# Will this change to a Trainium2 kernel pass its check?

The kernel runs 3 model parts in a row (jina, sd15, granite350) on the 8 cores of one Trainium2 chip. It is written with Tile and Bass and kept as a source tree under src/, which a build step joins into one file. The check builds it, runs it in the instruction-level simulator with the race detector on, and compares the outputs with a reference. The source before the change passes.

## The change

~~~diff
--- a/src/jina/run.py
+++ b/src/jina/run.py
@@ -122,8 +122,6 @@
     send(k, port["sx"], HALF, first.moves_rows(k))
     finish.residual(k, 2, row[2].ready)
     proj.turned(k, 2, row[2])
-    for t in (1, 2):
-        finish.biased(k, t, gone)
     ffn.gated(k, 1)
     more(memory)
     freed = last(k)
--- a/src/sd15/run.py
+++ b/src/sd15/run.py
@@ -14,7 +14,9 @@
     v = sattend.values(k, (gathered, *s.w_in["wv"]))
     k.stream.hold(port["sv"].gone())
     sloads.take(k, ("wup", "wdown"))
-    qkv.diagonals(k, freed)
+    for t in (1, 2):
+        finish.biased(k, t, attended)
+    qkv.diagonals(k, (*freed, *j.res_in[1:]))
     sloads.spread(k, "g_c", "b_c")
     keys.rotation(k)
     turn = lambda lane, *which: lambda: keys.turn(k, attended, lane, *which)
~~~

## Review

The diff moves the loop of finish.biased for t in 1 and 2 out of src/jina/run.py into src/sd15/run.py, with attended in place of gone, and adds j.res_in[1:] to the waits of qkv.diagonals. This look at src/jina/run.py asks what gone is, what follows the removed lines, and what freed covers.

~~~text
$ cat -n src/jina/run.py | sed -n '75,150p'
75	    gloads.cache(k, "k", (1, 2), gone)
76	    gloads.turns(k, gone)
77	    proj.turned(k, 0, row[0])
78	    proj.moments(k, row[1])
79	    proj.root(k, row[1])
80	    apart = {t: proj.norm_apart(k, t, row, lane) for t, lane in ((1, k.pool), (2, k.dve))}
81	    more = lambda stage, n=1: [next(stage, None) for _ in range(n)]
82	    raising = ffn.up(k)
83	    more(raising, 2)
84	    more(apart[1])
85	    more(raising, 2)
86	    j.gm_in, j.bm_in, j.bd_in = (consts.spread_row(k, out, j.w_in[n]) for n, out in (("g_m", j.jg_m), ("b_m", j.jb_m), ("b_down", j.jb_d)))
87	    sloads.spread(k, "g_a", "b_a")
88	    more(apart[1], 2)
89	    finish.biased(k, 0, gone)
90	    more(raising, 3)
91	    more(ffn.down(k, 0), 3)
92	    finish.residual(k, 1, row[1].ready)
93	    k.stream.hold(port["js0"].gone())
94	    sloads.take(k, ("wgate",))
95	    gloads.cache(k, "k", (3,), gone)
96	    sloads.take(k, ("g_c", "b_c", "g_m", "b_m"))
97	    sloads.biases(k)
98	    row[2] = proj.project(k, 2, k.acc.take(k.pe))
99	    proj.moments(k, row[2])
100	    proj.root(k, row[2])
101	    proj.turned(k, 1, row[1], (k.act, k.act))
102	    memory = sattend.memory(k)
103	    more(memory)
104	    own, one, two = finish.rows(k, (0,), (j.jy0,)), ffn.up_apart(k, 1), ffn.up_apart(k, 2)
105	    more(own)
106	    more(one)
107	    more(own)
108	    more(apart[2])
109	    more(own)
110	    more(one, 2)
111	    more(own, 2)
112	    normed = first.normed(k, j.y_in)
113	    more(normed, 2)
114	    more(apart[2])
115	    more(one)
116	    more(normed)
117	    more(apart[2])
118	    more(normed)
119	    projected = last(k)
120	    more(normed)
121	    more(one, 2)
122	    send(k, port["sx"], HALF, first.moves_rows(k))
123	    finish.residual(k, 2, row[2].ready)
124	    proj.turned(k, 2, row[2])
125	    for t in (1, 2):
126	        finish.biased(k, t, gone)
127	    ffn.gated(k, 1)
128	    more(memory)
129	    freed = last(k)
130	    k.nc.scalar.preload_act_table_set(EXP)
131	    w(6)()
132	    return gone, projected, freed, two
~~~

The first hunk shows the removed loop sat between proj.turned and ffn.gated in src/jina/run.py. This look at src/sd15/run.py, the file of the second hunk, asks what attended and freed are there and what stands before and after the new loop.

~~~text
$ cat -n src/sd15/run.py | sed -n '1,60p'
1	from src.common import norm
2	from src.common.exchange import HALF, ONE, send
3	from src.common.steps import EXP, GELU, hands, last, steps
4	from src.granite import keys, loads as gloads, qkv
5	from src.jina import ffn as jffn, finish
6	from src.sd15 import attend as sattend, ffn as sffn, first, loads as sloads, output
7	def sd15(k, attended, projected, freed, raising):
8	    j, s, port, w = k.j, k.s, k.port, hands(k)
9	    more = lambda n: [next(raising, None) for _ in range(n)]
10	    here = port["sh"].here()
11	    gathered = first.gathered(k, here)
12	    kT = sattend.keys(k, (here, *s.w_in["wk"]))
13	    qT = sattend.queries(k, s.swq, lambda c: s.hT[:, :, c, :], (here, *s.w_in["wq"]))
14	    v = sattend.values(k, (gathered, *s.w_in["wv"]))
15	    k.stream.hold(port["sv"].gone())
16	    sloads.take(k, ("wup", "wdown"))
17	    qkv.diagonals(k, freed)
18	    sloads.spread(k, "g_c", "b_c")
19	    keys.rotation(k)
20	    turn = lambda lane, *which: lambda: keys.turn(k, attended, lane, *which)
21	    low = jffn.down(k, 1)
22	    blocks = (s.skT, s.sv, kT, v), (s.skTo, s.svo, port["sk"].here(), port["sv"].here())
23	    steps(sattend.attend(k, port["srm"], blocks, qT, s.smix, s.srm), None, lambda: (k.nc.scalar.preload_act_table_set(GELU), more(2)))
24	    send(k, port["y0"], ONE, finish.moves_rows(k, 0, j.jy0), (port["srm"].here(),))
25	    sloads.spread(k, "g_m", "b_m")
26	    k.stream.hold(port["srm"].gone())
27	    gloads.cache(k, "k", range(4, 8), attended)
28	    sloads.take(k, ("wco",))
29	    gloads.cache(k, "v", (0, 1), projected)
30	    steps(output.output(k, port["srm"], s.srm, s.swo, "sd15_b_o", s.sx, (s.sg_c, [s.gc_in]), (s.sb_c, [s.bc_in]), (port["sx"].here(), s.w_in["wo"], s.w_in["b_o"]), norm.inverse_root_by_pool),
31	          lambda: qkv.prepare(k, 0, 1, 2), None, lambda: more(4))
32	    k.nc.scalar.preload_act_table_set(EXP)
33	    jffn.gated(k, 2)
34	    raised = ((k.pe.sem, k.pe.n),)
35	    qT = sattend.queries(k, s.swcq, lambda c: s.shT[:, c, :].rearrange("p (q r) -> p q r", q=4), (*s.hT_in, s.w_in["wcq"]))
36	    w(3)()
37	    steps(sattend.attend(k, port["src"], [(s.skTm, s.svm, s.mem_in, s.mem_in)], qT, s.smixc, s.src), None, lambda: (next(low), next(low)))
38	    k.stream.hold(port["src"].gone())
39	    gloads.cache(k, "v", (2, 3), projected)
40	    gloads.ffn(k, "gate", raised)
41	    gloads.cache(k, "v", (4, 5, 6), projected)
42	    last_low = jffn.down(k, 2)
43	    steps(output.output(k, port["src"], s.src, s.swco, "sd15_b_co", s.sx2, (s.sg_m, [s.gm_in]), (s.sb_m, [s.bm_in]), (s.x2_in, s.w_in["wco"], s.w_in["b_co"]), norm.inverse_root),
44	          lambda: (next(low), qkv.prepare(k, 3, 4)), None, None, lambda: (k.nc.scalar.preload_act_table_set(GELU), next(last_low), next(last_low), next(last_low), turn(k.act, 0)()))
45	    parted = (j.downed,)
46	    crossed = last(k)
47	    keys.clear_queries(k, crossed)
48	    steps(sffn.up(k), None, turn(k.dve, 1), turn(k.act, 2), None, turn(k.dve, 3))
49	    k.nc.scalar.preload_act_table_set(EXP)
50	    sffn.down(k)
51	    k.stream.hold(port["srs"].gone())
52	    gloads.ffn(k, "up", raised)
53	    ground = last(k)
54	    qkv.double(k)
55	    own = finish.rows(k, (1, 2), [j.jy12[:, i] for i in range(2)])
56	    next(own)
57	    next(own)
58	    turn(k.dve, 4)()
59	    sffn.turned(k, port["srs"].here())
60	    sffn.roots(k)
~~~

Both hunks call finish.biased. This look at src/jina/finish.py, the likely home of that name because src/jina/run.py uses it, asks which tiles biased reads and writes, which engine issues it, and which waits its third argument becomes.

~~~text
$ cat -n src/jina/finish.py | sed -n '1,60p'
1	from src.common import norm
2	from src.common.base import ALU
3	from src.common.exchange import SELF, send
4	from src.jina.config import EPS, first
5	BLOCK = 192
6	CUTS = tuple((c, a, b, lo) for c in range(4) for a, b, lo in ((0, 160, 160 * c), (160, 192, 640 + 32 * c)))
7	def residual(k, t, ready):
8	    j = k.j
9	    def moves(me):
10	        q = me // 2
11	        return [(me, j.jx1[32 * q : 32 * q + 32, t, lo : lo + b - a], j.jxr[32 * c : 32 * c + 32, t, a:b], 1) for c, a, b, lo in CUTS]
12	    send(k, k.port[f"xr{t}"], SELF, moves, ready)
13	def biased(k, t, after):
14	    j = k.j
15	    k.pool.wait(k.port[f"xr{t}"].here(), j.bd_in, *after)
16	    j.res_in[t] = k.pool.mark(k.nc.gpsimd.tensor_tensor(out=j.jxrb[:, t], in0=j.jxr[:, t], in1=j.jb_d, op=ALU.add))
17	def rows(k, ts, outs):
18	    j, nc = k.j, k.nc
19	    acc = k.acc.take(k.pe)
20	    k.pe.wait(*(k.port[f"js{t}"].here() for t in ts), k.consts_in)
21	    for i, t in enumerate(ts):
22	        for c, a, b, lo in CUTS:
23	            mm = nc.tensor.matmul(acc.ap[32 * c : 32 * c + 32, 0, BLOCK * i + a : BLOCK * i + b], lhsT=k.stack4, rhs=j.jrs[:, t, lo : lo + b - a], start=True, stop=True)
24	    done = k.pe.mark(mm)
25	    yield
26	    sts = [k.ln_ring.take(k.dve, k.act) for _ in ts]
27	    parts = [(acc.ap[:, 0, BLOCK * i : BLOCK * i + BLOCK],) * 2 + (0, BLOCK) for i in range(len(ts))]
28	    ticks = []
29	    for t, st, (v, *_) in zip(ts, sts, parts):
30	        k.dve.wait(done, j.res_in[t])
31	        ticks.append(norm.block_stats(k, st.ap, v, k.dve.mark(nc.vector.tensor_tensor(out=v, in0=v, in1=j.jxrb[:, t], op=ALU.add))))
32	    yield
33	    done = [norm.block_sums(k, st.ap, tick, acc.ap[:, 1, 2 * i : 2 * i + 2]) for i, (st, tick) in enumerate(zip(sts, ticks))][-1]
34	    yield
35	    k.dve.wait(j.gm_in, j.bm_in)
36	    roots = [norm.inverse_root_by_pool(k, st.ap, norm.block_moments(k, st.ap, acc.ap[:, 1, 2 * i : 2 * i + 2], done), 128, EPS, -1.0) for i, st in enumerate(sts)]
37	    ticks = [norm.centered(k, [part], st.ap, j.jg_m, 128) for part, st in zip(parts, sts)]
38	    yield
39	    for out, part, st, *ready in zip(outs, parts, sts, ticks, roots):
40	        j.y_in, = norm.scaled(k, out, [part], st.ap, ready, j.jb_m, 128)
41	        st.free = (j.y_in,)
42	    acc.free = (j.y_in,)
43	    yield
44	def moves_rows(k, t, out):
45	    def of(me):
46	        at = first(me % 2, t) + 32 * (me // 2)
47	        return [(0, out[32 * c : 32 * c + 32, a:b], k.y0[at : at + 32, lo : lo + b - a], 1) for c, a, b, lo in CUTS]
48	    return of
~~~

biased runs on the Pool queue, waits for port xr{t}, bd_in and after, adds jxr and jb_d, and writes jxrb; rows reads it after res_in. Those lines do not show placement. Following these names from src/jina/finish.py: where are they and gone, freed and attended placed or set?

~~~text
$ grep -rnE 'jxr|jb_d|bd_in|res_in|diagonals|attended|"xr|\bdiag' src
src/schedule.py:10:PORTS = "xr0 xr1 xr2 jm0 jm1 jm2 js0 js1 js2 y0 y00 sh sk sv sx srm src srs y1 gx gr grm grs y2".split()
src/jina/plan.py:20:    ("ffn", "jxr", [128, 3, 192], BF), ("tail", "jxrb", [128, 3, 192], F32), ("keep", "jb_d", [128, 192], BF),
src/jina/plan.py:29:    j.res_in = [None] * 3
src/jina/run.py:13:    consts.clear_rows(k, j.jg_a, j.jb_a, j.jg_m, j.jb_m, j.jb_d, s.sg_a, s.sb_a, s.sg_c, s.sb_c, s.sg_m, s.sb_m)
src/jina/run.py:59:    attended = last(k)
src/jina/run.py:70:    gone = attended + tuple(port[f"jm{t}"].gone() for t in range(3))
src/jina/run.py:86:    j.gm_in, j.bm_in, j.bd_in = (consts.spread_row(k, out, j.w_in[n]) for n, out in (("g_m", j.jg_m), ("b_m", j.jb_m), ("b_down", j.jb_d)))
src/jina/finish.py:11:        return [(me, j.jx1[32 * q : 32 * q + 32, t, lo : lo + b - a], j.jxr[32 * c : 32 * c + 32, t, a:b], 1) for c, a, b, lo in CUTS]
src/jina/finish.py:12:    send(k, k.port[f"xr{t}"], SELF, moves, ready)
src/jina/finish.py:15:    k.pool.wait(k.port[f"xr{t}"].here(), j.bd_in, *after)
src/jina/finish.py:16:    j.res_in[t] = k.pool.mark(k.nc.gpsimd.tensor_tensor(out=j.jxrb[:, t], in0=j.jxr[:, t], in1=j.jb_d, op=ALU.add))
src/jina/finish.py:30:        k.dve.wait(done, j.res_in[t])
src/jina/finish.py:31:        ticks.append(norm.block_stats(k, st.ap, v, k.dve.mark(nc.vector.tensor_tensor(out=v, in0=v, in1=j.jxrb[:, t], op=ALU.add))))
src/jina/loads.py:44:    for n, out in (("g_m", j.jg_m), ("b_m", j.jb_m), ("b_down", j.jb_d)):
src/sd15/run.py:7:def sd15(k, attended, projected, freed, raising):
src/sd15/run.py:17:    qkv.diagonals(k, freed)
src/sd15/run.py:20:    turn = lambda lane, *which: lambda: keys.turn(k, attended, lane, *which)
src/sd15/run.py:27:    gloads.cache(k, "k", range(4, 8), attended)
src/granite/qkv.py:15:def diagonals(k, after):
src/granite/qkv.py:20:    g.diag_in = k.pool.mark(inst)
src/granite/qkv.py:28:        k.pe.wait(g.diag_in, *g.in_["qkv"])
src/granite/qkv.py:29:        k.dve.wait(k.pe.mark(product(k, mm.ap[:, :384], [(g.gdiag[:, i, :], g.gwqkv[:, i, :]) for i in ((c, c + XT) if c < 3 else (c,))])), g.rot_in, g.diag_in)
~~~

src/sd15/run.py passes freed to qkv.diagonals, and the change adds res_in of tiles 1 and 2 to it. The import on line 4 there points to src/granite/qkv.py: what does diagonals write, on which engine, and does it use the waits on each write?

~~~text
$ cat -n src/granite/qkv.py | sed -n '1,60p'
1	from concourse import bass
2	from src.common.base import ACTF, ALU
3	from src.common.blocks import copy, product
4	from src.common.consts import column
5	from src.granite.config import D, E, EPS, HN, KT, N, S, SCALE, XT
6	def inverse_rms(k, st, parts, tick, n):
7	    nc = k.nc
8	    k.act.wait(tick)
9	    for i, (ap, scratch) in enumerate(parts):
10	        inst = nc.scalar.activation(out=scratch, in_=ap, func=ACTF.Square, accum_out=st[:n, i : i + 1])
11	    k.dve.wait(k.act.mark(inst))
12	    k.act.wait(k.dve.mark(nc.vector.scalar_tensor_tensor(out=st[:n, 13:14], in0=st[:n, 0:1], scalar=2.0, in1=st[:n, 1:2], op0=ALU.mult, op1=ALU.add)))
13	    k.act.then(nc.scalar.activation(out=st[:n, 14:15], in_=st[:n, 13:14], func=ACTF.Ln, scale=1.0 / D, bias=EPS))
14	    return k.act.mark(nc.scalar.activation(out=st[:n, 15:16], in_=st[:n, 14:15], func=ACTF.Exp, scale=-0.5))
15	def diagonals(k, after):
16	    g = k.g
17	    k.pool.wait(k.cols_in, k.ident_in, *after)
18	    for i in range(KT):
19	        inst = k.nc.gpsimd.tensor_scalar(out=g.gdiag[:, i, :], in0=k.ident, scalar1=column(k, "granite350_g_a", i), scalar2=None, op0=ALU.mult)
20	    g.diag_in = k.pool.mark(inst)
21	def prepare(k, *which):
22	    nc, g = k.nc, k.g
23	    t1, t2 = g.gtmp[:, 0], g.gtmp[:, 1]
24	    heads = lambda ap: ap.rearrange("p (n e) -> p n e", n=HN)
25	    halves = lambda ap: ap.rearrange("p (n t e) -> p n t e", n=HN, t=2)
26	    for c in which:
27	        mm = k.mm.take(k.pe)
28	        k.pe.wait(g.diag_in, *g.in_["qkv"])
29	        k.dve.wait(k.pe.mark(product(k, mm.ap[:, :384], [(g.gdiag[:, i, :], g.gwqkv[:, i, :]) for i in ((c, c + XT) if c < 3 else (c,))])), g.rot_in, g.diag_in)
30	        w = mm.ap[:, 0:320]
31	        nc.vector.tensor_copy(out=g.gwv[:, c, :], in_=mm.ap[:, 320:384])
32	        nc.vector.tensor_tensor(out=heads(t1), in0=heads(w), in1=g.grot[:, 0].rearrange("p t e -> p (t e)").unsqueeze(1).to_broadcast([128, HN, E]), op=ALU.mult)
33	        for t in range(2):
34	            inst = nc.vector.tensor_tensor(out=halves(t2)[:, :, t, :], in0=halves(w)[:, :, 1 - t, :], in1=g.grot[:, 1, t, :].unsqueeze(1).to_broadcast([128, HN, 32]), op=ALU.mult)
35	        mm.free = (k.dve.then(inst),)
36	        g.turned_in = k.dve.then(nc.vector.tensor_tensor(out=g.gwr[:, c, :, 0:E], in0=heads(t1), in1=heads(t2), op=ALU.add))
37	def double(k):
38	    g = k.g
39	    k.dve.wait(g.turned_in)
40	    g.ready = copy(k, k.dve, g.gwr[:, :, :, E : 2 * E], g.gwr[:, :, :, 0:E])
41	def project(k, arrived):
42	    nc, g = k.nc, k.g
43	    mm = k.mm.take(k.pe)
44	    k.pe.wait(g.ready, arrived)
45	    for n in range(HN):
46	        done = product(k, mm.ap[:, N * n : N * n + N].rearrange("p (q s) -> p q s", q=4), [(g.gwr[:, c, n, :], g.gxT[:, :, c, :]) for c in range(XT)])
47	    done = k.pe.mark(done)
48	    k.dve.wait(arrived)
49	    g.xc_in = k.dve.mark(nc.vector.tensor_copy(out=g.gxc.rearrange("p c (q s) -> p q c s", q=4), in_=g.gxT))
50	    yield
51	    g.new_in = []
52	    for par, lane in enumerate((k.act, k.dve)):
53	        lo = E * par
54	        rows = g.gqb[lo : lo + E].rearrange("p t i c -> p (t i c)")
55	        dst = bass.AP(tensor=rows.tensor, offset=rows.offset + 4 * par, ap=[list(rows.ap[0]), [2048, 2], [136, 16], [1, 4]])
56	        src = mm.ap[lo : lo + E, 0:256].rearrange("p (h t i w) -> p t i h w", h=4, t=2, w=2)[:, :, :, :, par]
57	        key = mm.ap[lo : lo + E, 256:320].rearrange("p (i w) -> p i w", w=2)[:, :, par : par + 1]
58	        lane.wait(done, g.clear_in)
59	        for t in range(2):
60	            one = bass.AP(tensor=dst.tensor, offset=dst.offset + 2048 * t, ap=[list(dst.ap[0]), [136, 16], [1, 4]])
~~~

The grep put jxr in region ffn, jxrb in tail and jb_d in keep at src/jina/plan.py line 20; diagonals writes gdiag on Pool after its waits. Following line 20: how long do those regions live, and which other tiles share them?

~~~text
$ cat -n src/jina/plan.py | sed -n '1,60p'
1	from src.common.base import BF, F32
2	from src.common.order import Ring, split
3	from src.jina.config import D, FM, KT, OWN, T
4	PLAN = (
5	    ("first", "jrm", [128, 3, 6, 128], BF), ("keep", "jrs", [128, 3, D], BF),
6	    ("short", "jx_other", [128, 3, D], BF), ("short", "jxT", [128, KT, T], BF),
7	    ("short", "jwq", [128, KT, 192], BF), ("short", "jwk", [128, KT, 192], BF), ("short", "jwv", [128, KT, 192], BF),
8	    ("att", "jkT", [128, 2, T], BF), ("att", "jqT", [128, 2, OWN], BF), ("att", "jv", [128, 6, 192], BF),
9	    ("att", "jposk", [128, T], F32), ("att", "jposq", [128, 3], F32), ("att", "jslope", [128, 4], BF), ("att", "jslopef", [128, 4], F32),
10	    ("att", "jgap", [128, 3, T], F32), ("att", "jbias", [128, 3, T], F32), ("att", "js", [128, 2, T], F32),
11	    ("att", "jp", [128, 2, T], BF), ("att", "jpT", [128, 2, 6, 128], BF), ("att", "jst", [128, 4, 4], F32),
12	    ("att", "jmix", [128, 2, 192], BF), ("att", "jmab", [128, 3, 128], BF), ("att", "jmc", [64, 3, 128], BF),
13	    ("pro", "jx", [128, 3, D], BF), ("pro", "jwo", [128, 6, D], BF), ("pro", "jg_a", [128, D], BF), ("pro", "jb_a", [128, D], BF),
14	    ("ffn", "jwgate", [128, KT, 128 * FM], BF), ("ffn", "jwup", [128, KT, 128 * FM], BF), ("ffn", "jwdown", [128, FM, D], BF),
15	    ("ffn", "jg_m", [128, 192], BF), ("ffn", "jb_m", [128, 192], BF),
16	    ("ffn", "jx1", [128, 3, D], BF), ("ffn", "jpart", [128, 3, D], BF), ("ffn", "jy0", [128, 192], BF), ("ffn", "jy12", [128, 2, 192], BF),
17	    ("ffn", "jx1T2", [128, KT, 128], BF), ("ffn", "jhid1", [128, FM, 128], BF), ("ffn", "jhid2", [128, FM, 128], BF), ("ffn", "jgel2", [128, FM, 128], BF),
18	    ("ffn", "jx1T0", [128, KT, 128], BF), ("ffn", "jx1T1", [128, KT, 128], BF), ("ffn", "jhid0", [128, FM, 128], BF), ("ffn", "jg", [128, 4, 128], F32),
19	    ("ffn", "jgel1", [128, FM, 128], BF),
20	    ("ffn", "jxr", [128, 3, 192], BF), ("tail", "jxrb", [128, 3, 192], F32), ("keep", "jb_d", [128, 192], BF),
21	)
22	def rings(k):
23	    j = k.j
24	    j.bias, j.s, j.p, j.pT = (Ring(j, n, split(c)) for n, c in (("jbias", 3), ("js", 2), ("jp", 2), ("jpT", 2)))
25	    j.st, j.gact = Ring(j, "jst", split(4)), Ring(j, "jg", split(4))
26	    j.mix, j.gap = Ring(j, "jmix", split(2)), Ring(j, "jgap", split(3))
27	    j.xT_in, j.x1T_in, j.hid_in = [None] * 6, [None] * 3, [None] * 3
28	    j.k_in, j.q_in = {}, {}
29	    j.res_in = [None] * 3
~~~

gdiag of src/granite/qkv.py line 19 is written after the waits that the change extends, and jxr and jxrb were placed by region names. This look asks where the regions ffn, tail and keep, gdiag, and the placing code stand in src/.

~~~text
$ grep -rnE '"tail"|"ffn"|gdiag|[Aa]rena|\("keep"' src
src/schedule.py:3:from src.common.arena import Arena
src/schedule.py:14:        k.arena = Arena(k, stack)
src/schedule.py:16:            k.arena.fill(space, plan)
src/schedule.py:17:        k.arena.banks(k)
src/schedule.py:23:            k.arena.rows(k, i, outs[i].shape)
src/common/section.py:12:    k.arena.named()
src/common/section.py:17:        done[fin, len(k.lanes)] = k.arena.named()
src/common/arena.py:10:    "ffn": (89024, 54336),
src/common/arena.py:13:    "last": (24320, 4608), "tail": (68608, 3520),
src/common/arena.py:19:class Arena:
src/common/arena.py:23:        stack.enter_context(k.nc.sbuf_tensor("arena", [128, SIZE // 4], F32))
src/common/consts.py:5:    ("keep", "zero", [128, 256], BF), ("keep", "ident", [128, 128], BF), ("keep", "quarter", [128, 128], BF),
src/common/consts.py:6:    ("keep", "ones", [128, 128], BF), ("keep", "ones4", [128, 128], BF),
src/common/consts.py:7:    ("keep", "stack4", [128, 32], BF), ("keep", "odd4", [128, 16], BF), ("keep", "odd16", [128, 64], BF), ("keep", "stack16", [64, 16], BF),
src/common/consts.py:8:    ("keep", "spread", [64, 2, 128], BF), ("keep", "flat", [128, 128], BF), ("keep", "cols", [128, 128], F32),
src/common/consts.py:9:    ("keep", "brow0", [128, 768], BF), ("keep", "brow1", [128, 640], BF),
src/common/consts.py:10:    ("keep", "ln", [128, 4, 16], F32), ("keep", "mhalf", [128, 1], F32), ("keep", "blocks", [128, 128], F32),
src/jina/plan.py:5:    ("first", "jrm", [128, 3, 6, 128], BF), ("keep", "jrs", [128, 3, D], BF),
src/jina/plan.py:14:    ("ffn", "jwgate", [128, KT, 128 * FM], BF), ("ffn", "jwup", [128, KT, 128 * FM], BF), ("ffn", "jwdown", [128, FM, D], BF),
src/jina/plan.py:15:    ("ffn", "jg_m", [128, 192], BF), ("ffn", "jb_m", [128, 192], BF),
src/jina/plan.py:16:    ("ffn", "jx1", [128, 3, D], BF), ("ffn", "jpart", [128, 3, D], BF), ("ffn", "jy0", [128, 192], BF), ("ffn", "jy12", [128, 2, 192], BF),
src/jina/plan.py:17:    ("ffn", "jx1T2", [128, KT, 128], BF), ("ffn", "jhid1", [128, FM, 128], BF), ("ffn", "jhid2", [128, FM, 128], BF), ("ffn", "jgel2", [128, FM, 128], BF),
src/jina/plan.py:18:    ("ffn", "jx1T0", [128, KT, 128], BF), ("ffn", "jx1T1", [128, KT, 128], BF), ("ffn", "jhid0", [128, FM, 128], BF), ("ffn", "jg", [128, 4, 128], F32),
src/jina/plan.py:19:    ("ffn", "jgel1", [128, FM, 128], BF),
src/jina/plan.py:20:    ("ffn", "jxr", [128, 3, 192], BF), ("tail", "jxrb", [128, 3, 192], F32), ("keep", "jb_d", [128, 192], BF),
src/sd15/plan.py:6:    ("keep", "hT", [128, 4, KT, 32], BF), ("keep", "skTo", [E, HEADS, 128], BF), ("keep", "svo", [128, W], BF), ("keep", "sx", [128, D], BF),
src/sd15/plan.py:7:    ("keep", "srm", [128, KT, 128], BF), ("keep", "src", [128, KT, 128], BF), ("keep", "srs", [128, D], BF),
src/build.py:3:The modules import each other as usual, by full path: "from src.common.arena import place", "from src.common import arena".
src/granite/plan.py:5:    ("keep", "gxT", [128, 4, XT, 16], BF), ("keep", "groot", [128, 2], F32), ("keep", "grm", [128, KT, N], BF), ("keep", "grs", [128, 4, 2, N], BF),
src/granite/plan.py:18:    ("gffn", "gwr", [128, XT, HN, 2 * E], BF), ("gffn", "gwv", [128, XT, E], BF), ("gffn", "gdiag", [128, KT, 128], BF),
src/granite/qkv.py:19:        inst = k.nc.gpsimd.tensor_scalar(out=g.gdiag[:, i, :], in0=k.ident, scalar1=column(k, "granite350_g_a", i), scalar2=None, op0=ALU.mult)
src/granite/qkv.py:29:        k.dve.wait(k.pe.mark(product(k, mm.ap[:, :384], [(g.gdiag[:, i, :], g.gwqkv[:, i, :]) for i in ((c, c + XT) if c < 3 else (c,))])), g.rot_in, g.diag_in)
~~~

The plan puts jxr in ffn, jxrb in tail, gdiag in gffn; src/common/arena.py lines 10 and 13 give offsets for ffn and tail. Following those lines: what are the offset of gffn and the other spaces, do tail or ffn overlap another space, and what is stacked in order?

~~~text
$ cat -n src/common/arena.py | sed -n '1,70p'
1	from contextlib import ExitStack
2	from concourse import mybir
3	from src.common.base import BF, F32, Space
4	from src.common.order import Ring
5	ZONES = {
6	    "keep": (0, 24320),
7	    "first": (24320, 4608),
8	    "att": (28928, 43200),
9	    "pro": (72128, 16896),
10	    "ffn": (89024, 54336),
11	    "short": (143360, 20736),
12	    "sd": (164096, 47104),
13	    "last": (24320, 4608), "tail": (68608, 3520),
14	    "gcache": (28928, 39680), "gval": (72128, 16896), "gffn": (89024, 54336),
15	    "sact": (143360, 13824), "sfirst": (157184, 6912), "slate": (157184, 6912),
16	    "gturn": (164096, 16512), "gact": (180608, 11200), "gout": (191808, 19200),
17	}
18	SIZE = 212736
19	class Arena:
20	    def __init__(self, k, stack: ExitStack):
21	        self.nc, self.tensors, self.dram = k.nc, [], []
22	        self.base = -(-k.nc.sbuf_base // 32) * 32
23	        stack.enter_context(k.nc.sbuf_tensor("arena", [128, SIZE // 4], F32))
24	        self.used = {z: 0 for z in ZONES}
25	        self.psum = stack.enter_context(k.nc.psum_tensor("banks", [128, 8, 512], F32))
26	        k.tensors["psum"] = self.psum
27	    def place(self, space, zone, name, shape, dtype):
28	        first, size = ZONES[zone]
29	        at = self.used[zone]
30	        n = mybir.dt.size(dtype)
31	        for d in shape[1:]:
32	            n *= d
33	        self.used[zone] = at + -(-n // 32) * 32
34	        assert self.used[zone] <= size, f"zone {zone} is full at {name}: {self.used[zone]}"
35	        t = self.nc.alloc_sbuf_tensor_at(name, list(shape), dtype, offset=self.base + first + at)
36	        self.tensors.append(t)
37	        space.tensors[name] = t
38	    def fill(self, space, plan):
39	        for zone, name, shape, dtype in plan:
40	            if name is None:
41	                self.used[zone] += shape
42	            else:
43	                self.place(space, zone, name, shape, dtype)
44	    def named(self):
45	        names, Space.named = Space.named, set()
46	        return [t[:] for t in [*self.tensors, self.psum, *self.dram] if t.name in names]
47	    def rows(self, k, i, shape):
48	        t = self.nc.dram_tensor(f"rows_{i}", list(shape), BF)
49	        self.dram.append(t)
50	        k.tensors[f"y{i}"] = t
51	    def banks(self, k):
52	        one = Ring(k, "psum", lambda p: [p[:, i, :] for i in range(4)])
53	        k.tr, k.mm = one.part(0, 1), one.part(2, 3)
54	        k.acc = Ring(k, "psum", lambda p: [p[:, 4:6, :], p[:, 6:8, :]])
~~~

The grep put gdiag in space gffn at src/granite/plan.py line 18, with gwr and gwv before it. This look at that file asks which tiles precede gdiag in its space, and which granite tiles lie in spaces that could cover jxr or jxrb.

~~~text
$ cat -n src/granite/plan.py | sed -n '1,45p'
1	from src.common.base import BF, F32
2	from src.common.order import Ring, split
3	from src.granite.config import B, D, E, FM, HN, KT, N, PAIRS, S, XT
4	PLAN = (
5	    ("keep", "gxT", [128, 4, XT, 16], BF), ("keep", "groot", [128, 2], F32), ("keep", "grm", [128, KT, N], BF), ("keep", "grs", [128, 4, 2, N], BF),
6	    ("gcache", "gkc", [128, PAIRS, 2, 2 * E], BF), ("gval", "gvc", [128, PAIRS, 2, 2 * E], BF),
7	    ("gcache", "gcs", [128, 2, 32], BF), ("gcache", "grot", [128, 2, 2, 32], F32), ("gcache", "gwqkv", [128, KT, 384], BF),
8	    ("gcache", "gkT", [128, PAIRS, S + 2], BF),
9	    ("gact", "gqb", [128, 2, 16, 128], BF), ("gact", "gxc", [128, XT, N], BF), ("gact", "gvn", [N, E], BF), ("gact", "gvx", [128, 2, 128], BF),
10	    ("gact", "gst", [128, 2, 8], F32), ("gact", "gp", [128, 2, S + 2], BF),
11	    ("gturn", "gpT", [128, 2, 2, 128], BF), ("gturn", "gdn", [128, 2, 128], BF),
12	    ("gturn", "gmix", [128, 2, N], BF), ("gturn", "gact", [128, 2, 128], F32), ("gturn", "ghid", [128, FM, N], BF),
13	    ("gturn", "gx2", [128, KT, N], F32), ("gturn", "gsq", [128, KT, N], BF), ("gturn", "groots", [128, 2, N], F32), ("gturn", "gh2T", [128, KT, N], BF),
14	    ("gturn", "gpart", [128, KT, N], BF), ("gturn", "gy", [N, 256], BF),
15	    ("gout", "gwo", [128, KT, D], BF),
16	    ("gffn", "gwgate", [128, KT, 128 * FM], BF), ("gffn", "gwup", [128, KT, 128 * FM], BF), ("gffn", None, 2048, None),
17	    ("gffn", "gwdown", [128, FM, D], BF), ("gffn", None, 18304, None),
18	    ("gffn", "gwr", [128, XT, HN, 2 * E], BF), ("gffn", "gwv", [128, XT, E], BF), ("gffn", "gdiag", [128, KT, 128], BF),
19	    ("last", "gyall", [B, D], BF), ("last", "gtmp", [128, 2, 320], F32),
20	)
21	def rings(k):
22	    g = k.g
23	    g.in_ = {}
24	    g.st, g.p, g.act = (Ring(g, n, split(2)) for n in ("gst", "gp", "gact"))
25	    g.weights_in, g.keys_in = [None] * 2, [None] * 8
~~~

src/common/arena.py puts ffn and gffn at one base, 89024; tail (68608, 3520) lies in att (28928, 43200). Hazards: gdiag over jxr; jxrb over att tiles that jm sends read; freed losing res_in; Pool order. This look asks what sizes the configs give, where freed is used, and where waits are defined.

~~~text
$ grep -rnE '^[A-Z, ]*\b(KT|FM|XT|HN|OWN|T|E|D)\b[A-Z, ]* = |freed\b|def (last|wait|here|gone|mark|then|send)\(' src
src/common/order.py:7:    def mark(self, inst):
src/common/order.py:11:    def wait(self, *ticks):
src/common/order.py:18:    def then(self, inst):
src/common/steps.py:7:def last(k):
src/common/exchange.py:11:    def here(self):
src/common/exchange.py:13:    def gone(self):
src/common/exchange.py:17:def send(k, port, engines, moves, after=()):
src/jina/config.py:1:T, D, F = 768, 768, 3072
src/jina/config.py:4:HEADS, E = 3, 64
src/jina/config.py:5:KT = D // 128
src/jina/config.py:6:OWN = T // 2
src/jina/config.py:7:FM = F // 4 // 128
src/jina/run.py:129:    freed = last(k)
src/jina/run.py:132:    return gone, projected, freed, two
src/jina/loads.py:42:def last(k):
src/sd15/config.py:1:T, D, F, R, C = 256, 640, 2560, 128, 768
src/sd15/config.py:4:HEADS, E = 2, 80
src/sd15/config.py:5:KT = D // 128
src/sd15/config.py:6:FM = F // 4 // 128
src/sd15/run.py:7:def sd15(k, attended, projected, freed, raising):
src/sd15/run.py:17:    qkv.diagonals(k, freed)
src/granite/config.py:1:B, D, G, E, S, F = 128, 1024, 4, 64, 256, 2048
src/granite/config.py:5:KT = D // 128
src/granite/config.py:8:FM = F // 4 // 128
src/granite/config.py:9:XT = 5
src/granite/config.py:10:HN = 5
~~~

Configs give jina KT 6, FM 6, D 768 and granite KT 8, FM 4, XT 5, HN 5. jxr lies at 53120 to 54272 of ffn and gdiag at 51968 to 54016 of gffn, so they overlap. The grep put wait at src/common/order.py line 11: does a later wait on one engine inherit earlier ones?

~~~text
$ cat -n src/common/order.py | sed -n '1,60p'
1	from copy import copy
2	from src.common.base import BF, Space
3	class Lane:
4	    def __init__(self, k, eng, name):
5	        self.eng, self.sem, self.n, self.seen = eng, k.tc.alloc_semaphore(f"lane_{name}"), 0, {}
6	        self.in_order = name == "pe"
7	    def mark(self, inst):
8	        inst.then_inc(self.sem, 1)
9	        self.n += 1
10	        return self.sem, self.n
11	    def wait(self, *ticks):
12	        for sem, n in ticks:
13	            if self.seen.get(sem.name, 0) < n and not (self.in_order and sem is self.sem):
14	                self.eng.wait_ge(sem, n)
15	                self.seen[sem.name] = n
16	    def knows(self, ticks):
17	        return all(self.seen.get(sem.name, 0) >= n for sem, n in ticks)
18	    def then(self, inst):
19	        tick = self.mark(inst)
20	        self.wait(tick)
21	        return tick
22	class Slot:
23	    def __init__(self, ap):
24	        self.ap, self.free = ap, ()
25	    @property
26	    def bf(self):
27	        return self.ap.bitcast(BF)
28	class Ring:
29	    def __init__(self, space, name, cut=None):
30	        self.tensor = space.tensors[name]
31	        self.slots, self.at = [Slot(ap) for ap in (cut(self.tensor[:]) if cut else [self.tensor[:]])], -1
32	    def part(self, *which):
33	        other = copy(self)
34	        other.slots, other.at = [self.slots[i] for i in which], -1
35	        return other
36	    def take(self, *lanes):
37	        Space.named.add(self.tensor.name)
38	        self.at += 1
39	        slot = self.slots[self.at % len(self.slots)]
40	        assert slot.free is not None, f"{self.tensor.name}: slot {self.at % len(self.slots)} is still in use"
41	        for lane in lanes:
42	            lane.wait(*slot.free)
43	        slot.free = None
44	        return slot
45	def split(n):
46	    return lambda ap: [ap[:, i] for i in range(n)]
~~~

finish.biased waits for port xr{t}.here(), and gone holds jm{t}.gone(); the last grep placed last, here, gone and send in src/common/steps.py and src/common/exchange.py. This look asks what last returns, what here and gone count, and which engines issue the sends and Pool work around the new position.

~~~text
$ grep -rnE 'k\.lanes|def (last|here|gone|hold)\(|return .*\bn\)|return .*(self\.|sem)|"j[ms]|port\[f"|k\.pool\.wait|jmab|jmc' src
src/schedule.py:33:            deliver(k, f"y{i}", (k.port["grm"], k.port["y00"], k.port[f"y{i}"]), getattr(k, f"y{i}"), outs[i])
src/common/norm.py:26:    k.pool.wait(tick)
src/common/norm.py:39:    return scaled(k, out, parts, st, (centered(k, parts, st, gain, n), root), bias, n)
src/common/section.py:8:    k.lanes = (k.pe, k.act, k.dve, k.pool, k.sp)
src/common/section.py:15:        for lane in k.lanes:
src/common/section.py:17:        done[fin, len(k.lanes)] = k.arena.named()
src/common/arena.py:46:        return [t[:] for t in [*self.tensors, self.psum, *self.dram] if t.name in names]
src/common/stream.py:14:        return self.sems[i], self.count[i]
src/common/stream.py:15:    def hold(self, *ticks):
src/common/stream.py:21:        return sem, n
src/common/stream.py:26:        return sem, n
src/common/order.py:10:        return self.sem, self.n
src/common/order.py:17:        return all(self.seen.get(sem.name, 0) >= n for sem, n in ticks)
src/common/order.py:27:        return self.ap.bitcast(BF)
src/common/order.py:46:    return lambda ap: [ap[:, i] for i in range(n)]
src/common/consts.py:24:    k.pool.wait(k.ident_in)
src/common/steps.py:7:def last(k):
src/common/steps.py:8:    return tuple((lane.sem, lane.n) for lane in (k.pe, k.act, k.dve, k.pool))
src/common/steps.py:10:    return lambda n: lambda: warm(k, n)
src/common/exchange.py:11:    def here(self):
src/common/exchange.py:12:        return self.sem, self.total
src/common/exchange.py:13:    def gone(self):
src/common/exchange.py:14:        return self.out, self.sent
src/common/exchange.py:19:    k.pool.wait(*after)
src/common/exchange.py:33:    k.pool.wait(*(p.gone() for p in k.port.values()))
src/jina/proj.py:15:    k.pe.wait(k.port[f"jm{t}"].here())
src/jina/plan.py:9:    ("att", "jposk", [128, T], F32), ("att", "jposq", [128, 3], F32), ("att", "jslope", [128, 4], BF), ("att", "jslopef", [128, 4], F32),
src/jina/plan.py:10:    ("att", "jgap", [128, 3, T], F32), ("att", "jbias", [128, 3, T], F32), ("att", "js", [128, 2, T], F32),
src/jina/plan.py:11:    ("att", "jp", [128, 2, T], BF), ("att", "jpT", [128, 2, 6, 128], BF), ("att", "jst", [128, 4, 4], F32),
src/jina/plan.py:12:    ("att", "jmix", [128, 2, 192], BF), ("att", "jmab", [128, 3, 128], BF), ("att", "jmc", [64, 3, 128], BF),
src/jina/plan.py:24:    j.bias, j.s, j.p, j.pT = (Ring(j, n, split(c)) for n, c in (("jbias", 3), ("js", 2), ("jp", 2), ("jpT", 2)))
src/jina/plan.py:25:    j.st, j.gact = Ring(j, "jst", split(4)), Ring(j, "jg", split(4))
src/jina/plan.py:26:    j.mix, j.gap = Ring(j, "jmix", split(2)), Ring(j, "jgap", split(3))
src/jina/run.py:65:    k.stream.hold(port["jm0"].gone())
src/jina/run.py:67:    k.stream.hold(port["jm1"].gone())
src/jina/run.py:69:    k.stream.hold(port["jm2"].gone())
src/jina/run.py:70:    gone = attended + tuple(port[f"jm{t}"].gone() for t in range(3))
src/jina/run.py:93:    k.stream.hold(port["js0"].gone())
src/jina/finish.py:12:    send(k, k.port[f"xr{t}"], SELF, moves, ready)
src/jina/finish.py:15:    k.pool.wait(k.port[f"xr{t}"].here(), j.bd_in, *after)
(53 lines in all)
~~~

Lane.wait remembers reached counts for each engine; last returns the PE, Act, DVE and Pool counts. The printed part of 53 lines did not show which tile jm sends read or which engine issues every send; that stays unread, but Pool met gone at line 89 of src/jina/run.py. Does the check agree that the moved adds are ordered?

## Verdict

1. Change: the Pool adds jxr + jb_d into jxrb for tiles 1 and 2 move past freed (src/jina/run.py:129) to before qkv.diagonals, with sd15's parameter attended passed where gone stood.
2. jxr against gdiag, the heaviest risk: ffn and gffn share base 89024. jxr lies at 53120 to 54272 (FM 6, KT 6), gdiag at 51968 to 54016 (FM 4, KT 8), so gdiag overwrites parts of all three jxr tiles. Formerly freed held the Pool count after the adds. Now the adds precede diagonals on Pool, and res_in[1:] is waited for (qkv.py:17); Lane.wait skips own counts for PE alone, so the wait is real. Tile 0 was marked at line 89, below freed's Pool count. Closed.
3. jxrb over att: tail starts 39680 bytes into att and jxrb takes 2304, up to 41984; jmab starts at 41632. gone adds the jm sends to attended. Pool met gone in biased(k, 0, gone), line 89, before the moved adds. Closed whichever tile these sends read. gcache ends at 68608, where tail begins.
4. Reader: finish.rows waits for res_in[t] (finish.py:30); rows for (1, 2) comes at src/sd15/run.py:55, after the loop. Closed.
5. Blocking: xr1 and xr2 are sent at lines 92 and 123, before the new place; bd_in is older. The bodies of Pool work in between were not all read, so a cycle is unlikely but not fully closed.
6. Result: passes.

Forecast: passes.

## The check

~~~text
tile_stack_jina_sd15_granite350.py: 38 modules, 1774 lines
Relative error of output 0 in the simulator: 4.874e-03
Relative error of output 1 in the simulator: 7.590e-03
Relative error of output 2 in the simulator: 8.019e-03
1 passed
~~~

## What the pass rests on

The run passed, with all three errors below 1e-2, so the moved adds are ordered. In src/sd15/run.py the added res_in ticks stand between the Pool reads of jxr and the Pool writes of gdiag over it. This look asks what docs/ says of two accesses on one engine in the race detector.

~~~text
$ grep -rnE '[Rr]ace|same engine|same-engine|in order|in-order|pipelin' docs
(library or docs, not printed)
~~~

Lane.wait at src/common/order.py line 13 skips own counts for the PE lane alone. This look asks, from the library's text on the race detector and on RaceCondition, whether two instructions of one Pool queue without a wait between them count as ordered.

~~~text
$ grep -rnE 'RaceCondition|race_detect|detect_race|same engine|same-engine' lib/concourse
(library or docs, not printed)
~~~

The docs grep showed no rule on one engine in its first 40 lines; the library grep pointed to lib/concourse/race_detector.pyi lines 41 to 54 and 141. This look there asks what the detector takes as ordering two accesses of one engine.

~~~text
$ cat -n lib/concourse/race_detector.pyi | sed -n '1,80p'
(library or docs, not printed)
~~~

The library grep did not itself say whether one Pool queue orders a read before an overwrite. This look in docs/trainium-docs/programming-models asks what is stated on write after read between two instructions of one engine.

~~~text
$ grep -rnE 'race detector|WAR|write.after.read|same engine|same-engine|own engine|one engine' docs/trainium-docs/programming-models
(library or docs, not printed)
~~~

The first 80 lines of the stub give no rule for a read and a later overwrite on one Pool queue. The docs grep pointed to docs/trainium-docs/programming-models/02-tile.md line 118: a critical section is raw, and Tile puts no waits of its own between the instructions of the body, even those of a single engine. This look there asks what its own text says the author must wait for, write after read included.

~~~text
$ cat -n docs/trainium-docs/programming-models/02-tile.md | sed -n '112,175p'
(library or docs, not printed)
~~~

The page says that a critical section is raw and leaves even the order inside one engine to the author, in its lines 116 to 169. This patch takes away just the added res_in ticks. Does the detector then report the Pool writes of gdiag against the Pool reads of jxr?

The added j.res_in[1:] makes Pool wait for its own adds on jxr tiles 1 and 2 before it writes gdiag over those bytes (gdiag 51968 to 54016, jxr 53120 to 54272 from base 89024). Lane.wait skips own counts for the PE lane alone, which suggests that Pool's queue order is not taken as completion. Without the ticks, freed covers the older Pool count only, so the write of gdiag after the read of jxr is unordered, likely a data race.

~~~diff
--- a/src/sd15/run.py
+++ b/src/sd15/run.py
@@ -16,7 +16,7 @@
     sloads.take(k, ("wup", "wdown"))
     for t in (1, 2):
         finish.biased(k, t, attended)
-    qkv.diagonals(k, (*freed, *j.res_in[1:]))
+    qkv.diagonals(k, freed)
     sloads.spread(k, "g_c", "b_c")
     keys.rotation(k)
     turn = lambda lane, *which: lambda: keys.turn(k, attended, lane, *which)
~~~

Data race: RaceCondition from the race detector, naming a Pool tensor_scalar that writes gdiag and a Pool tensor_tensor that reads jxr; the build itself succeeds.

~~~text
tile_stack_jina_sd15_granite350.py: 38 modules, 1774 lines
E   concourse.bass_interp.WorkerRaceCondition: Worker process crashed during simulation: 2 (exit code 1), 6 (exit code 1), 8 (exit code 1)
E   Worker 2 raised bass_rust.RaceCondition: Single-core race (core 1)
E   WRITE(timed_kernel/gdiag_240) without proper synchronization with prior op READ(timed_kernel/jxr_156) which is Pool instruction #60, but this WRITE is only synchronized with Pool instructions through #59.
E   Prior Instruction I-5956 :  PL TensorTensor wait:S[port_xr1]>=8 out=[dt.float32@timed_kernel/jxrb_157_set+192:[[576, 128], [1, 192]]] in=[dt.bfloat16@timed_kernel/jxr_156_set+192:[[576, 128], [1, 192]], dt.bfloat16@timed_kernel/jb_d_158_set:[[192, 128], [1, 192]]] op=AluOpType.add  update:S[lane_pool]++1 layer=timed_kernel
E   Current Instruction I-5967 :  PL TensorScalarPtr out=[dt.bfloat16@timed_kernel/gdiag_240_set+768:[[1024, 128], [1, 128]]] in=[dt.bfloat16@timed_kernel/ident_95_set:[[128, 128], [1, 128]], dt.float32@timed_kernel/cols_105_set+92:[[128, 128], [1, 1]]] op0=AluOpType.mult reverse0=False op1=AluOpType.bypass reverse1=False apply_transpose=False is_tensor_scalar_addr=False is_scalar_tensor_tensor=False is_tensor_tensor_scan=False negate_second_output=False  layer=timed_kernel
E   Prior READ AP: PhysicalAccessPattern(ap=[[576, 128], [1, 192]], offset=192, dtype=dt.bfloat16, dynamic_ap_info=None, memref='timed_kernel/jxr_156', memsetref='timed_kernel/jxr_156_set', shape_register=None, bass_ap=None)
E   Current WRITE AP: PhysicalAccessPattern(ap=[[1024, 128], [1, 128]], offset=768, dtype=dt.bfloat16, dynamic_ap_info=None, memref='timed_kernel/gdiag_240', memsetref='timed_kernel/gdiag_240_set', shape_register=None, bass_ap=None)
E   Shadow view of prior READ:888
E   Shadow view of current WRITE:905
E   Prior Instruction Traceback:
E     File "test_sim_stack_jina_sd15_granite350.py", line 1161, in test_tile_stack_jina_sd15_granite350
E       _rtest()
E     File "test_sim_stack_jina_sd15_granite350.py", line 867, in test_tile_stack_jina_sd15_granite350
E       _ret = tile_stack_jina_sd15_granite350_kernel(tc, ins, outs)
E     File "src/main.py:8, in tile_stack_jina_sd15_granite350_kernel
E       schedule__run(tc, ins, outs)
E     File "src/schedule.py:30, in schedule__run
E       crossed, *free = sd15_run__sd15(k, *free)
E     File "src/sd15/run.py:18, in sd15_run__sd15
E       jina_finish__biased(k, t, attended)
E     File "src/jina/finish.py:16, in jina_finish__biased
E       j.res_in[t] = k.pool.mark(k.nc.gpsimd.tensor_tensor(out=j.jxrb[:, t], in0=j.jxr[:, t], in1=j.jb_d, op=common_base__ALU.add))
E   Current Instruction Traceback:
E     File "test_sim_stack_jina_sd15_granite350.py", line 1161, in test_tile_stack_jina_sd15_granite350
E       _rtest()
E     File "test_sim_stack_jina_sd15_granite350.py", line 867, in test_tile_stack_jina_sd15_granite350
E       _ret = tile_stack_jina_sd15_granite350_kernel(tc, ins, outs)
E     File "src/main.py:8, in tile_stack_jina_sd15_granite350_kernel
E       schedule__run(tc, ins, outs)
E     File "src/schedule.py:30, in schedule__run
E       crossed, *free = sd15_run__sd15(k, *free)
E     File "src/sd15/run.py:19, in sd15_run__sd15
E       granite_qkv__diagonals(k, freed)
E     File "src/granite/qkv.py:19, in granite_qkv__diagonals
E       inst = k.nc.gpsimd.tensor_scalar(out=g.gdiag[:, i, :], in0=k.ident, scalar1=common_consts__column(k, "granite350_g_a", i), scalar2=None, op0=common_base__ALU.mult)
E   caused by RuntimeError: in instruction I-5967: OpDebugInfo(OpDebugInfoData { op_name: None, tensorizer_id: None, filename: Some("tile_stack_jina_sd15_granite350.py"), lineno: Some(709), bass_funcname: Some("granite_qkv__diagonals"), kernel_name: Some("test_tile_stack_jina_sd15_granite350:timed_kernel"), 
E   (The other workers' errors are in this exception's `raised`, and on stderr.)
1 failed
~~~

## Why

Zones ffn and gffn start at the same offset in src/common/arena.py, and gdiag covers part of jxr. In src/sd15/run.py the moved finish.biased adds read jxr on Pool, then qkv.diagonals writes gdiag on Pool. The changed kernel waits there for j.res_in[1:], the lane_pool counts of those adds, and passed. With both ticks removed and freed kept, the run ended in a RaceCondition: the gdiag write was synchronized with Pool only through #59, while the jxr read, the add of tile 1, was #60. The runs do not separate the two ticks. In these versions, gdiag's write held where its waits included a Pool count reaching the last jxr add, and raced where they stopped short, although Pool issued the adds first.

Read before the verdict: src/jina/run.py:75-150, src/sd15/run.py:1-60, src/jina/finish.py:1-60, src/granite/qkv.py:1-60, src/jina/plan.py:1-60, src/common/arena.py:1-70, src/granite/plan.py:1-45, src/common/order.py:1-60.
